# Will this change to a Trainium2 kernel pass its check?

The kernel runs 3 model parts in a row (cnx2, whispe, mpt1b) on the 8 cores of one Trainium2 chip. It is written with Tile and Bass and kept as a source tree under src/, which a build step joins into one file. The check builds it, runs it in the instruction-level simulator with the race detector on, and compares the outputs with a reference. The source before the change passes.

## The change

~~~diff
--- a/src/common/norm.py
+++ b/src/common/norm.py
@@ -11,7 +11,7 @@
     m = L.pool.mark(nc.gpsimd.tensor_tensor(rs[:], rs[:], power, ALU.pow))
     s.last(L.pool, rs, g.t["power"])
     return m
-def pair_norm(g, s, key, src, z, src_tensor, eps, after=(), keep=None):
+def pair_norm(g, s, key, src, z, src_tensor, eps, after=(), keep=None, meanwhile=None):
     t, L, nc = g.t, g.lanes, g.nc
     act, dve = L.act, L.dve
     st, mv, rs = (t[n + key] for n in ("st", "mv", "rs"))
@@ -26,7 +26,10 @@
         m_k = (act.mark(nc.scalar.copy(keep[:], src)),)
         s.done(m_k[0], keep, src_tensor)
     dve.wait(dve.mark(nc.vector.bn_aggr(mv[:], st[:])))
-    dve.wait(inverse_deviation(g, s, rs, mv[:, 1:2], eps, t["power"][:, 0:1]), *m_k)
+    m_r = inverse_deviation(g, s, rs, mv[:, 1:2], eps, t["power"][:, 0:1])
+    if meanwhile:
+        meanwhile()
+    dve.wait(m_r, *m_k)
     m = dve.mark(nc.vector.tensor_scalar(z[:], src if keep is None else keep[:], mv[:, 0:1], rs[:, 0:1], ALU.subtract, ALU.mult))
     s.done(m, st, mv, rs, z, src_tensor, *([keep] if m_k else []))
     return m, m_k
--- a/src/common/transpose.py
+++ b/src/common/transpose.py
@@ -4,7 +4,7 @@
 def pair_blocks(c):
     return 64, [(128 * (2 * c + j), [(128 * j + 64 * h, 2 * j + h, 4 * h + 2 * c + j) for h in range(2)]) for j in range(2)]
 def to_channels(g, s, z, blocks, banks, sets, after, chunks=(0, 1), holds=None):
-    t, L, nc = g.t, g.lanes, g.nc
+    t, L, nc, marks = g.t, g.lanes, g.nc, []
     for c in chunks:
         lane = (L.dve, L.act)[c]
         width, parts = blocks(c)
@@ -25,8 +25,10 @@
                         m = nc.vector.tensor_scalar_mul(out, src, gk) if bk is None else nc.vector.tensor_scalar(out, src, gk, bk, ALU.mult, ALU.add)
                     else:
                         m = nc.scalar.mul(out, src, gk) if bk is None else nc.scalar.activation(out, src, ACT.Identity, bias=bk, scale=gk)
-            s.done(lane.mark(m), *(holds or [outs[c]]), banks[c], cols)
+            marks.append(lane.mark(m))
+            s.done(marks[-1], *(holds or [outs[c]]), banks[c], cols)
     s.last(L.pe, z, t["ident"], *(banks[c] for c in chunks))
+    return marks
 def columns(g, s, rows, n, bank, cols):
     t, L, nc = g.t, g.lanes, g.nc
     ps = bank[:].bitcast(BF)
--- a/src/mpt1b/fold.py
+++ b/src/mpt1b/fold.py
@@ -1,8 +1,8 @@
 from src.common.consts import ALU
-def fold(g, s, n, alone):
+def fold(g, s, n, alone=False, tiles=range(8)):
     t, L, nc = g.t, g.lanes, g.nc
     w, cols = t[f"w{n}3"], t["cols3"]
-    for k in range(8):
+    for k in tiles:
         if alone:
             first = L.dve.mark(nc.vector.tensor_scalar_mul(w[:, k, :], w[:, k, :], cols[:, k:k + 1]))
         else:
--- a/src/mpt1b/plan.py
+++ b/src/mpt1b/plan.py
@@ -13,7 +13,7 @@
     "S3": ("s1", 4352, [128, 128], F32), "T3": ("s1", 4864, [128, 129], F32), "P3": ("s1", 5408, [128, 128], BF),
     "D3": ("s1", 5920, [128, 128], BF), "mix3": ("s1", 6176, [128, 128], BF), "pT3": ("s1", 11584, [128, 2, 64, 2], BF),
     "o3": ("s1", 6432, [128, 128], BF), "y1r": ("s1", 6944, [128, 1024], BF), "y2": ("s1", 8992, [128, 1024], BF),
-    "rows3": ("const", 7424, [16, 128], BF), "mx3": ("s1", 11520, [128, 1], F32), "sm3": ("s1", 11552, [128, 1], F32),
+    "rows3": ("const", 7424, [16, 128], BF), "mxT": ("s1", 11520, [128, 1], F32), "smT": ("s1", 11552, [128, 1], F32),
 }
 ARRIVALS = ("rmix3", "ry2")
 
--- a/src/mpt1b/scores.py
+++ b/src/mpt1b/scores.py
@@ -4,7 +4,7 @@
 def scores(g, s, b_s, b_t):
     t, L, nc = g.t, g.lanes, g.nc
     pe, act, dve, pool = L.all
-    S, T, P, D, mx, sm = (t[n] for n in ("S3", "T3", "P3", "D3", "mx3", "sm3"))
+    S, T, P, D, mx, sm = (t[n] for n in ("S3", "T3", "P3", "D3", "mxT", "smT"))
     caches = [t[f"KT{c}"] for c in range(8)]
     for h in range(2):
         for b in range(64):
--- a/src/schedule.py
+++ b/src/schedule.py
@@ -49,19 +49,19 @@
         fold(g, s)
         columns(g, s, t["rows2"], config2.N_COLS, b[0], t["cols2"])
     st.issue("load.residual", load1.residual(g), queue=g.nc.scalar)
-    st.issue("load.K0", g.K[:4], after=[t["h12"]])
+    st.issue("load.K0", g.K[:4] + load2.qkv_weights(g), after=[t["h12"]])
     consts.selections(g.nc, t, L)
     qkv3.slope_bias(g)
     with L.section("cnx2.up") as s:
         mix3.clear_weights(g, s)
         grn.sizes(g, s, up(g, s))
     grn.send(g)
+    st.issue("load.wq", g.w3[:1] + g.K[4:6])
     with L.section("cnx2.gap2") as s:
         flip(g, s, 0)
         flip(g, s, 1)
         columns(g, s, t["rows3"], 16, b[1], t["cols3"])
-        warm(g, s, 4, b[7], t["wup1a"])
-    st.issue("load.qkv", load2.qkv_weights(g) + g.K[4:6], after=[t["allp1"]])
+        warm(g, s, 4, b[7], t["wdn1"])
     for c in range(3):
         with L.section(f"cnx2.down{c}") as s:
             ready = None
@@ -70,7 +70,7 @@
                 act_table(g, ACT.Exp)
             down1.down(g, s, c, ready)
         down1.send(g, c)
-    st.issue("load.K6", g.K[6:] + g.wo2[:1], sent=[t["yp12"]])
+    st.issue("load.K6", g.K[6:7], sent=[t["yp12"]])
     with L.section("cnx2.owned") as s:
         down1.down(g, s, 3, only=0)
         m = merge(g, s, False, b[6])
@@ -89,8 +89,9 @@
         down1.down(g, s, 3, only=1, ring="down1 rest")
         for c in range(2, 7):
             flip(g, s, c)
+        fold3(g, s, "q")
     down1.send(g, 3)
-    st.issue("load.o2", g.wo2[1:], sent=[t["hs2b"]])
+    st.issue("load.o2", g.wo2, sent=[t["hs2b"]])
     a = g.attention = Attention(g)
     with L.section("whispe.first") as s:
         m_q, m_k, m_v = qkv(g, s)
@@ -99,56 +100,80 @@
         a.soft(s, 0)
         a.scores(s, 1)
         a.scores(s, 2, m_v)
-        a.weigh(s, 0)
+        a.norm(s, 0)
+        a.turn(s, 0)
         a.largest(s, 1)
         a.value(s, 0, m_v)
         a.keep(s, 0)
     a.send_first()
     g.root.collect("y0", t["y0"], 4)
-    st.issue("load.w3", g.mlp2 + g.w3, after=[t["rmixA"]])
+    st.issue("load.w3", g.mlp2 + g.w3[1:2] + g.K[7:] + g.w3[2:], after=[t["rmixA"]])
 def first_rows(g):
     t, b, st, L, a = g.t, g.banks, g.stream, g.lanes, g.attention
     with L.section("whispe.attend") as s:
         a.soft(s, 1)
         a.largest(s, 2)
         a.scores(s, 3)
-        for q in range(1, 7):
+        for q in (1, 2):
+            a.norm(s, q)
+            a.turn(s, q)
             a.soft(s, q + 1)
-            a.weigh(s, q)
-            if q < 6:
-                a.largest(s, q + 2)
-            if q > 1:
-                a.value(s, q - 1)
-            if q < 5:
-                a.scores(s, q + 3)
-            if q > 2:
-                a.keep(s, q - 2)
-            if q == 4:
-                m_o = oproj(g, s, True, b[0])
-        m_z, m_k = pair_norm(g, s, "_A", b[0][:], t["zA"], b[0], config2.EPS, [m_o], keep=t["x2A"])
+            a.largest(s, q + 2)
+            if q == 1:
+                a.scores(s, 4)
+        a.value(s, 1)
+        m_o = oproj(g, s, True, b[0])
+        a.soft(s, 4)
+        a.norm(s, 3)
+        a.norm(s, 4)
+        a.turn(s, 3)
+        a.scores(s, 5)
+        m_z, m_k = pair_norm(g, s, "_A", b[0][:], t["zA"], b[0], config2.EPS, [m_o], keep=t["x2A"], meanwhile=lambda: a.largest(s, 5))
+        a.value(s, 2)
+        a.turn(s, 4)
+        a.soft(s, 5)
+        a.scores(s, 6)
+        a.keep(s, 1)
+        a.largest(s, 6)
+        m_h = to_channels(g, s, t["zA"], pair_blocks, (b[0], b[2]), [((t["hAa"], t["hAb"]), t["cols2"], config2.COL_GM, config2.COL_BM)], ([m_z, *m_k], [m_z, a.marks["exp", 5]]))
+        a.scores(s, 7)
+        a.soft(s, 6)
+        a.largest(s, 7)
+        a.soft(s, 7)
         act_table(g, ACT.Gelu_apprx_tanh)
-        a.weigh(s, 7)
+        a.norm(s, 5)
+        a.norm(s, 6)
+        a.value(s, 3)
+        a.keep(s, 2)
+        a.norm(s, 7)
+        m = mlp_first.up(g, s, b[0], m_h)
+        a.turn(s, 5)
+        a.value(s, 4)
+        a.turn(s, 6)
+        a.keep(s, 3)
+        a.keep(s, 4)
+        mlp_first.down(g, s, b[2:4], m, a.marks["exp", 7], a.marks["exp", 6])
+    mlp_first.send(g)
+    with L.section("whispe.attend2") as s:
+        a.value(s, 5)
+        a.turn(s, 7)
         a.value(s, 6)
         a.keep(s, 5)
-        to_channels(g, s, t["zA"], pair_blocks, (b[0], b[2]), [((t["hAa"], t["hAb"]), t["cols2"], config2.COL_GM, config2.COL_BM)], ([m_z, *m_k], [m_z, a.marks["exp", 5]]))
         a.value(s, 7)
         a.keep(s, 6)
         a.keep(s, 7)
     a.send()
-    with L.section("whispe.mlpA") as s:
-        fold3(g, s, "q", True)
-        mlp_first.up_down(g, s, b[0], b[2:4])
-    mlp_first.send(g)
     st.issue("load.V0", g.V[:2], after=[t["rypAb"]])
 def own_rows(g):
     t, b, st, L = g.t, g.banks, g.stream, g.lanes
     with L.section("whispe.owned") as s:
-        fold3(g, s, "k", False)
-        oproj(g, s, False, b[4])
+        fold3(g, s, "k", tiles=range(4))
         mlp_first.owned(g, s, b[0])
     mlp_first.send_owned(g)
     with L.section("whispe.normB") as s:
-        m, _ = pair_norm(g, s, "_B", b[4][:], t["zB"], b[4], config2.EPS, keep=t["x2B"])
+        fold3(g, s, "k", tiles=range(4, 8))
+        m = oproj(g, s, False, b[4])
+        m, _ = pair_norm(g, s, "_B", b[4][:], t["zB"], b[4], config2.EPS, [m], keep=t["x2B"])
         merge(g, s, True, b[7])
         to_mlp = t["zB"], pair_blocks, (b[5], b[6]), [((t["hsBa"], t["hsBb"]), t["cols2"], config2.COL_GM, config2.COL_BM)], ([m], [m])
         to_channels(g, s, *to_mlp, chunks=(0,))
@@ -169,7 +194,7 @@
         qkv3.queries(g, s, b[0], m)
     g.root.collect("y0B", t["y0B"], 4)
     with L.section("mpt1b.scores") as s:
-        m_w = fold3(g, s, "v", False)
+        m_w = fold3(g, s, "v")
         m = scores(g, s, b[1], b[2])
         m = *m, qkv3.values(g, s, b[3], m_w)
         act_table(g, ACT.Gelu_apprx_tanh)
--- a/src/whispe/attend.py
+++ b/src/whispe/attend.py
@@ -1,13 +1,13 @@
 from src.common import softmax
 from src.common.consts import ALU, BF
 from src.common.order import Ring
-from src.whispe.config import COL_V
+from src.whispe.config import AHEAD, COL_V
 class Attention:
     def __init__(self, g):
         b, t = g.banks, g.t
         self.g, self.marks = g, {}
         self.score = Ring(b[3], b[4], b[2])
-        self.weight = Ring(*((t[f"P{i}"], t[f"mx{i}"], t[f"sm{i}"]) for i in range(2)))
+        self.weight = Ring(*((t[f"Pw{i}"], t[f"mx{i}"], t[f"sm{i}"]) for i in range(AHEAD)))
         self.turned = Ring((b[5], t["PT0"]), (b[6], t["PT1"]))
         self.out = Ring(b[7], b[1])
         self.slot = {}
@@ -31,16 +31,19 @@
         self.score.give(at, m)
         s.done(m, P, mx, sm, bank)
     def credit_of(self, q):
-        return [self.marks[k, q - 2] for k in ("norm", "T") if (k, q - 2) in self.marks]
-    def weigh(self, s, q):
+        return [self.marks[k, q - AHEAD] for k in ("norm", "T") if (k, q - AHEAD) in self.marks]
+    def norm(self, s, q):
+        dve = self.g.lanes.dve
+        at, (P, mx, sm) = self.slot["P", q]
+        softmax.inverse(self.g, sm, self.marks["exp", q])
+        m = self.marks["norm", q] = dve.mark(self.g.nc.vector.tensor_scalar_mul(P[:], P[:], sm[:, 0:1]))
+        s.done(m, P, sm)
+    def turn(self, s, q):
         t, L, nc = self.g.t, self.g.lanes, self.g.nc
         pe, act, dve, pool = L.all
         at, (P, mx, sm) = self.slot["P", q]
-        softmax.inverse(self.g, sm, self.marks["exp", q])
-        m = self.marks["norm", q] = dve.mark(nc.vector.tensor_scalar_mul(P[:], P[:], sm[:, 0:1]))
-        s.done(m, P, sm)
         turn, (bank, PT) = self.slot["PT", q] = self.turned.take(pe)
-        pe.wait(m)
+        pe.wait(self.marks["norm", q])
         ps = bank[:].bitcast(BF)
         for k in range(4):
             m = nc.tensor.transpose(ps[:, k * 128:(k + 1) * 128], P[:, k * 128:(k + 1) * 128], t["ident"][:])
--- a/src/whispe/config.py
+++ b/src/whispe/config.py
@@ -1,5 +1,6 @@
 EPS = 1e-5
 SCALE = 0.125
+AHEAD = 4
 CHUNKS = ((0, 1), (2,), (3,))
 COL_GA, COL_BA, COL_GM, COL_BM, COL_Q, COL_K, COL_V, COL_UP = 0, 8, 16, 24, 32, 33, 34, 35
 COL_UP1, COL_GRN1 = 39, 43
--- a/src/whispe/mlp_first.py
+++ b/src/whispe/mlp_first.py
@@ -1,17 +1,23 @@
 from src.common.consts import ACT, ALU
 from src.whispe.config import ROW_UP, tile_of
-def up_down(g, s, b_up, downs):
+def up(g, s, bank, after):
     t, L, nc = g.t, g.lanes, g.nc
-    pe, act, dve, pool = L.all
+    L.pe.wait(*after)
     for m in range(4):
-        out, cols = b_up[:, 64 * m:64 * m + 64], slice(128 * m, 128 * m + 128)
+        out, cols = bank[:, 64 * m:64 * m + 64], slice(128 * m, 128 * m + 128)
         nc.tensor.matmul(out, t["brows"][:, cols], t["pick"][:, ROW_UP, :], start=True, stop=False)
         for kk in range(8):
             mm = nc.tensor.matmul(out, t["wup2"][:, tile_of(kk), cols], t["hA" + "ab"[kk // 4]][:, kk % 4, :], start=False, stop=(kk == 7))
-    act.wait(pe.mark(mm))
-    m = act.mark(nc.scalar.activation(t["hidA"][:].rearrange("p m q -> p (m q)"), b_up[:, :256], ACT.Gelu_apprx_tanh))
-    s.done(m, t["hidA"], b_up)
-    pe.wait(m)
+    mm = L.pe.mark(mm)
+    s.done(mm, *(t[n] for n in ("brows", "pick", "wup2", "hAa", "hAb")), bank)
+    L.act.wait(mm)
+    m = L.act.mark(nc.scalar.activation(t["hidA"][:].rearrange("p m q -> p (m q)"), bank[:, :256], ACT.Gelu_apprx_tanh))
+    s.done(m, t["hidA"], bank)
+    return m
+def down(g, s, downs, *after):
+    t, L, nc = g.t, g.lanes, g.nc
+    pe, act, dve, pool = L.all
+    pe.wait(*after)
     for c, (lane, copy) in enumerate(((dve, nc.vector.tensor_copy), (act, nc.scalar.copy))):
         for m in range(4):
             for h in range(2):
@@ -19,7 +25,7 @@
                 mm = nc.tensor.matmul(downs[c][64 * h:64 * h + 64, :256], t["hidA"][:, m, :], t["wdn2"][:, m, at:at + 256], start=(m == 0), stop=(m == 3))
         lane.wait(pe.mark(mm))
         s.done(lane.mark(copy(t["ypA" + "ab"[c]][:], downs[c][:, :256])), t["ypA" + "ab"[c]], downs[c])
-    s.last(pe, *(t[n] for n in ("brows", "pick", "wup2", "hAa", "hAb", "hidA", "wdn2")), b_up, *downs)
+    s.last(pe, t["hidA"], t["wdn2"], *downs)
 def send(g):
     t = g.t
     for c in "ab":
--- a/src/whispe/plan.py
+++ b/src/whispe/plan.py
@@ -14,7 +14,7 @@
     "z2": ("s2", 2048, [128, 512], BF), "zA": ("s2", 3072, [128, 512], BF), "zB": ("s2", 2048, [128, 512], BF),
     "hs2a": ("s2", 4096, [128, 4, 64], BF), "hs2b": ("s2", 4608, [128, 4, 64], BF),
     "qT": ("s2", 5120, [128, 512], BF), "kT": ("s2", 6144, [128, 512], BF), "v2": ("s2", 7168, [128, 4, 128], BF),
-    "P0": ("s2", 8192, [128, 512], BF), "P1": ("s2", 9216, [128, 512], BF),
+    **{f"Pw{i}": ("s2", at, [128, 512], BF) for i, at in enumerate((8192, 9216, 19072, 20096))},
     "PT0": ("s2", 10240, [128, 4, 128], BF), "PT1": ("s2", 11264, [128, 4, 128], BF),
     "mixA": ("s2", 12288, [128, 64], BF), "mixT": ("s2", 12416, [128, 8, 4, 16], BF), "x2A": ("s2", 13440, [128, 512], F32),
     "hAa": ("s2", 15488, [128, 4, 64], BF), "hAb": ("s2", 16000, [128, 4, 64], BF), "hidA": ("s2", 16512, [128, 4, 64], BF),
@@ -22,7 +22,7 @@
     "x2B": ("s2", 19072, [128, 512], F32), "hsBa": ("s2", 21120, [128, 4, 64], BF), "hsBb": ("s2", 21632, [128, 4, 64], BF),
     "y10": ("s2", 22144, [128, 512], BF), "y11": ("s2", 2048, [128, 512], BF),
     **{n: (*where, F32) for n, where in stats_plan(("_2", "_A", "_3", "_B"), "s2", 23168).items()},
-    **{n: ("s2", 23680 + 32 * i, [128, 1], F32) for i, n in enumerate(("mx0", "mx1", "sm0", "sm1"))},
+    **{f"{n}{2 * r + i}": (region, at + 64 * j + 32 * i, [128, 1], F32) for r, (region, at) in enumerate((("s2", 23680), ("s1", 12160))) for j, n in enumerate(("mx", "sm")) for i in range(2)},
 }
 ARRIVALS = ("h2a", "h2b", "hma", "hmb", "yA", "rmixA", "rmix", "rypAa", "rypAb", "rsA", "yr20", "yr21", "yr22")
 
~~~

## Review

The change adds attention tiles Pw2 and Pw3 at s2 offsets 19072 and 20096, where x2B is also placed. src/schedule.py holds the section order that most of the change rewrites. Which sections stand in lines 81 to 160, where the attention and first MLP rows are reordered by the change?

~~~text
$ cat -n src/schedule.py | sed -n '81,160p'
81	        to_channels(g, s, *to_whispe, chunks=(1,))
82	def enter_whispe(g):
83	    t, b, st, L = g.t, g.banks, g.stream, g.lanes
84	    for c in "ab":
85	        g.ex.gather(t["h2" + c][:], t["hs2" + c][:], "R p k c -> S p R k c", alone=(c == "b"))
86	    for h in range(2):
87	        g.ex.gather(t["yA"][:, h, :], t["y0"][64 * h:64 * h + 16, :], "R i c -> S (R i) c")
88	    with L.section("whispe.gap") as s:
89	        down1.down(g, s, 3, only=1, ring="down1 rest")
90	        for c in range(2, 7):
91	            flip(g, s, c)
92	    down1.send(g, 3)
93	    st.issue("load.o2", g.wo2[1:], sent=[t["hs2b"]])
94	    a = g.attention = Attention(g)
95	    with L.section("whispe.first") as s:
96	        m_q, m_k, m_v = qkv(g, s)
97	        a.scores(s, 0, m_q, m_k)
98	        a.largest(s, 0)
99	        a.soft(s, 0)
100	        a.scores(s, 1)
101	        a.scores(s, 2, m_v)
102	        a.weigh(s, 0)
103	        a.largest(s, 1)
104	        a.value(s, 0, m_v)
105	        a.keep(s, 0)
106	    a.send_first()
107	    g.root.collect("y0", t["y0"], 4)
108	    st.issue("load.w3", g.mlp2 + g.w3, after=[t["rmixA"]])
109	def first_rows(g):
110	    t, b, st, L, a = g.t, g.banks, g.stream, g.lanes, g.attention
111	    with L.section("whispe.attend") as s:
112	        a.soft(s, 1)
113	        a.largest(s, 2)
114	        a.scores(s, 3)
115	        for q in range(1, 7):
116	            a.soft(s, q + 1)
117	            a.weigh(s, q)
118	            if q < 6:
119	                a.largest(s, q + 2)
120	            if q > 1:
121	                a.value(s, q - 1)
122	            if q < 5:
123	                a.scores(s, q + 3)
124	            if q > 2:
125	                a.keep(s, q - 2)
126	            if q == 4:
127	                m_o = oproj(g, s, True, b[0])
128	        m_z, m_k = pair_norm(g, s, "_A", b[0][:], t["zA"], b[0], config2.EPS, [m_o], keep=t["x2A"])
129	        act_table(g, ACT.Gelu_apprx_tanh)
130	        a.weigh(s, 7)
131	        a.value(s, 6)
132	        a.keep(s, 5)
133	        to_channels(g, s, t["zA"], pair_blocks, (b[0], b[2]), [((t["hAa"], t["hAb"]), t["cols2"], config2.COL_GM, config2.COL_BM)], ([m_z, *m_k], [m_z, a.marks["exp", 5]]))
134	        a.value(s, 7)
135	        a.keep(s, 6)
136	        a.keep(s, 7)
137	    a.send()
138	    with L.section("whispe.mlpA") as s:
139	        fold3(g, s, "q", True)
140	        mlp_first.up_down(g, s, b[0], b[2:4])
141	    mlp_first.send(g)
142	    st.issue("load.V0", g.V[:2], after=[t["rypAb"]])
143	def own_rows(g):
144	    t, b, st, L = g.t, g.banks, g.stream, g.lanes
145	    with L.section("whispe.owned") as s:
146	        fold3(g, s, "k", False)
147	        oproj(g, s, False, b[4])
148	        mlp_first.owned(g, s, b[0])
149	    mlp_first.send_owned(g)
150	    with L.section("whispe.normB") as s:
151	        m, _ = pair_norm(g, s, "_B", b[4][:], t["zB"], b[4], config2.EPS, keep=t["x2B"])
152	        merge(g, s, True, b[7])
153	        to_mlp = t["zB"], pair_blocks, (b[5], b[6]), [((t["hsBa"], t["hsBb"]), t["cols2"], config2.COL_GM, config2.COL_BM)], ([m], [m])
154	        to_channels(g, s, *to_mlp, chunks=(0,))
155	    with L.section("whispe.normB2") as s:
156	        to_channels(g, s, *to_mlp, chunks=(1,))
157	    for c in "ab":
158	        g.ex.gather(t["hm" + c][:], t["hsB" + c][:], "R p k c -> S p R k c")
159	    with L.section("mpt1b.gap") as s:
160	        act_table(g, ACT.Exp)
~~~

Lines 81 to 160 showed first_rows passing banks b[0] and b[2] to to_channels and b[0] and b[2:4] to mlp_first.up_down, and own_rows after it. Which waits do soft, value, keep and scores of src/whispe/attend.py take, and which tiles do they release?

~~~text
$ cat -n src/whispe/attend.py | sed -n '1,80p'
1	from src.common import softmax
2	from src.common.consts import ALU, BF
3	from src.common.order import Ring
4	from src.whispe.config import COL_V
5	class Attention:
6	    def __init__(self, g):
7	        b, t = g.banks, g.t
8	        self.g, self.marks = g, {}
9	        self.score = Ring(b[3], b[4], b[2])
10	        self.weight = Ring(*((t[f"P{i}"], t[f"mx{i}"], t[f"sm{i}"]) for i in range(2)))
11	        self.turned = Ring((b[5], t["PT0"]), (b[6], t["PT1"]))
12	        self.out = Ring(b[7], b[1])
13	        self.slot = {}
14	    def scores(self, s, q, *after):
15	        t, L, nc = self.g.t, self.g.lanes, self.g.nc
16	        at, bank = self.slot["S", q] = self.score.take(L.pe)
17	        L.pe.wait(*after)
18	        for h in range(2):
19	            hp = slice(64 * h, 64 * h + 64)
20	            m = nc.tensor.matmul(bank[hp, :], t["qT"][hp, 64 * q:64 * q + 64], t["kT"][hp, :], start=True, stop=True)
21	        m = self.marks["S", q] = L.pe.mark(m)
22	        s.done(m, t["qT"], t["kT"], bank)
23	    def largest(self, s, q):
24	        at, (P, mx, sm) = self.slot["P", q] = self.weight.take(self.g.lanes.dve)
25	        bank = self.slot["S", q][1]
26	        m = self.marks["max", q] = softmax.largest(self.g, mx, bank[:], self.marks["S", q])
27	        s.done(m, mx, bank)
28	    def soft(self, s, q):
29	        (at, bank), (_, (P, mx, sm)) = self.slot["S", q], self.slot["P", q]
30	        m = self.marks["exp", q] = softmax.exponentials(self.g, P, bank[:], mx, sm, self.marks["max", q], *self.credit_of(q))
31	        self.score.give(at, m)
32	        s.done(m, P, mx, sm, bank)
33	    def credit_of(self, q):
34	        return [self.marks[k, q - 2] for k in ("norm", "T") if (k, q - 2) in self.marks]
35	    def weigh(self, s, q):
36	        t, L, nc = self.g.t, self.g.lanes, self.g.nc
37	        pe, act, dve, pool = L.all
38	        at, (P, mx, sm) = self.slot["P", q]
39	        softmax.inverse(self.g, sm, self.marks["exp", q])
40	        m = self.marks["norm", q] = dve.mark(nc.vector.tensor_scalar_mul(P[:], P[:], sm[:, 0:1]))
41	        s.done(m, P, sm)
42	        turn, (bank, PT) = self.slot["PT", q] = self.turned.take(pe)
43	        pe.wait(m)
44	        ps = bank[:].bitcast(BF)
45	        for k in range(4):
46	            m = nc.tensor.transpose(ps[:, k * 128:(k + 1) * 128], P[:, k * 128:(k + 1) * 128], t["ident"][:])
47	        m = self.marks["T", q] = pe.mark(m)
48	        self.weight.give(at, self.marks["exp", q])
49	        s.done(m, P, t["ident"], bank)
50	        act.wait(m, *([self.marks["PV", q - 2]] if ("PV", q - 2) in self.marks else []))
51	        m = self.marks["PT", q] = act.mark(nc.scalar.copy(PT[:].rearrange("p k q -> p (k q)"), ps[:, :512]))
52	        self.turned.give(turn, m)
53	        s.done(m, PT, bank)
54	    def value(self, s, q, *after):
55	        t, L, nc = self.g.t, self.g.lanes, self.g.nc
56	        PT = self.slot["PT", q][1][1]
57	        at, out = self.slot["O", q] = self.out.take(L.pe)
58	        L.pe.wait(self.marks["PT", q], *after)
59	        for h in range(2):
60	            hp = slice(64 * h, 64 * h + 64)
61	            for k in range(4):
62	                m = nc.tensor.matmul(out[hp, :64], t["v2"][:, k, hp], PT[:, k, hp], start=(k == 0), stop=(k == 3))
63	        m = self.marks["PV", q] = L.pe.mark(m)
64	        s.done(m, PT, t["v2"], out)
65	    def keep(self, s, q):
66	        t, L, nc = self.g.t, self.g.lanes, self.g.nc
67	        (at, out), bias = self.slot["O", q], t["cols2"][:, COL_V:COL_V + 1]
68	        L.dve.wait(self.marks["PV", q])
69	        if q == 0:
70	            s.done(L.dve.mark(nc.vector.tensor_scalar(t["mixA"][:], out[:, :64], bias, None, ALU.add)), t["mixA"])
71	        dst = t["mixT"][:, 4 * (q % 2):4 * (q % 2) + 4, q // 2, :]
72	        m = L.dve.mark(nc.vector.tensor_scalar(dst, out[:, :64].rearrange("p (r i) -> p r i", i=16), bias, None, ALU.add))
73	        self.out.give(at, m)
74	        s.done(m, t["mixT"], out, t["cols2"])
75	    def send_first(self):
76	        t = self.g.t
77	        self.g.ex.gather(t["rmixA"][:], t["mixA"][:], "R p q -> S p R q", alone=True)
78	    def send(self):
79	        t = self.g.t
80	        self.g.ex.scatter(t["rmix"][:], t["mixT"][:].rearrange("p s t i -> p (s t i)"), "R p (S c) -> S p R c")
~~~

In src/whispe/attend.py soft waits on the norm and T marks of line 34, weigh, whose second half becomes turn in the change, copies PT after PV of q-2 (line 50), and keep gives the out ring (line 73). How do Ring.take, Ring.give, marks and waits in src/common/order.py count, and do they merge or skip waits?

~~~text
$ cat -n src/common/order.py | sed -n '1,59p'
1	from contextlib import contextmanager
2	class Lane:
3	    def __init__(self, tc, engine, name):
4	        self.engine, self.sem, self.n, self.base = engine, tc.alloc_semaphore(name), 0, 0
5	    def mark(self, inst):
6	        inst.then_inc(self.sem, 1)
7	        self.n += 1
8	        return self, self.n
9	    def wait(self, *marks):
10	        need = {}
11	        for lane, n in marks:
12	            need[lane] = max(n, need.get(lane, 0))
13	        for lane, n in need.items():
14	            if n > lane.base:
15	                self.engine.wait_ge(lane.sem, n - lane.base)
16	class Ring:
17	    def __init__(self, *slots):
18	        self.slots, self.credits, self.n = slots, [()] * len(slots), 0
19	    def take(self, lane):
20	        at = self.n % len(self.slots)
21	        self.n += 1
22	        lane.wait(*self.credits[at])
23	        return at, self.slots[at]
24	    def give(self, at, *marks):
25	        self.credits[at] = marks
26	class Section:
27	    def __init__(self, settled):
28	        self.table, self.tail, self.settled, self.read = {}, [], settled, {}
29	    def done(self, mark, *tensors):
30	        lane, n = mark
31	        self.read.update({id(t): t for t in tensors if id(t) in self.settled})
32	        tensors = [t for t in tensors if id(t) not in self.settled]
33	        if tensors:
34	            self.table.setdefault((lane.sem, n - lane.base), []).extend(t[:] for t in tensors)
35	    def last(self, lane, *tensors):
36	        self.tail.append((lane, tensors))
37	class Lanes:
38	    def __init__(self, tc):
39	        nc = tc.nc
40	        self.tc = tc
41	        self.pe, self.act, self.dve, self.pool = (
42	            Lane(tc, e, n) for e, n in ((nc.tensor, "pe"), (nc.scalar, "act"), (nc.vector, "dve"), (nc.gpsimd, "pool")))
43	        self.all = (self.pe, self.act, self.dve, self.pool)
44	        self.settled = set()
45	    def settle(self, *tensors):
46	        self.settled |= {id(t) for t in tensors}
47	    @contextmanager
48	    def section(self, name):
49	        s = Section(self.settled)
50	        with self.tc.tile_critical(name=name, done=s.table):
51	            yield s
52	            for lane, tensors in s.tail:
53	                s.done((lane, lane.n), *tensors)
54	            used = [lane for lane in self.all if lane.n > lane.base]
55	            for lane in used:
56	                s.table.setdefault((lane.sem, lane.n - lane.base), [])
57	            s.table.setdefault((used[0].sem, 1), []).extend(t[:] for t in s.read.values())
58	        for lane in self.all:
59	            lane.base = lane.n
~~~

src/common/order.py showed that one semaphore per Lane is counted from lane.base, and that Lanes.section hands the table that Section fills to tile_critical as done, so order inside a section is by hand. Hazards to decide: s1 12160 and s2 19072 sharing, K and w3 load order, b[0] and b[2] reuse. What is placed in s1 and s2?

~~~text
$ grep -rnE '"(s1|s2)"|in stats_plan|def stats_plan' src
src/mpt1b/plan.py:10:    "z3": ("s1", 0, [128, 512], BF),
src/mpt1b/plan.py:11:    "h3a": ("s1", 1024, [128, 4, 64], BF), "h3b": ("s1", 1536, [128, 4, 64], BF),
src/mpt1b/plan.py:12:    "qT3": ("s1", 3072, [128, 128], BF), "prod3": ("s1", 3328, [128, 128], F32), "vT3": ("s1", 3840, [128, 128], F32),
src/mpt1b/plan.py:13:    "S3": ("s1", 4352, [128, 128], F32), "T3": ("s1", 4864, [128, 129], F32), "P3": ("s1", 5408, [128, 128], BF),
src/mpt1b/plan.py:14:    "D3": ("s1", 5920, [128, 128], BF), "mix3": ("s1", 6176, [128, 128], BF), "pT3": ("s1", 11584, [128, 2, 64, 2], BF),
src/mpt1b/plan.py:15:    "o3": ("s1", 6432, [128, 128], BF), "y1r": ("s1", 6944, [128, 1024], BF), "y2": ("s1", 8992, [128, 1024], BF),
src/mpt1b/plan.py:16:    "rows3": ("const", 7424, [16, 128], BF), "mx3": ("s1", 11520, [128, 1], F32), "sm3": ("s1", 11552, [128, 1], F32),
src/cnx2/plan.py:9:    "xT0": ("s1", 0, [128, 4, 102], BF), "xT1": ("s1", 832, [128, 4, 102], BF), "z1": ("s1", 1664, [96, 1024], BF),
src/cnx2/plan.py:10:    "hs1": ("s1", 3712, [128, OWN // ROWS, 8, ROWS], BF),
src/cnx2/plan.py:11:    "xr1": ("s1", 5248, [96, 1024], BF), "ls1": ("s1", 7296, [128, 1024], BF),
src/cnx2/plan.py:12:    "rows1": ("s1", 9344, [72, 128], BF), "move": ("s1", 9600, [128, 102], BF), "move32": ("s1", 11040, [128, 102], F32),
src/cnx2/plan.py:13:    "junk1": ("s1", 9856, [128, 256], BF),
src/cnx2/plan.py:14:    "st1": ("s1", 10624, [96, 2, 6], F32), "mv1": ("s1", 10688, [96, 2], F32), "rs1": ("s1", 10720, [96, 1], F32),
src/cnx2/plan.py:15:    "nm1": ("s1", 10752, [96, 1], F32), "sq1": ("s1", 12096, [128, 12], F32), "size1": ("s1", 10816, [128, 4], F32),
src/cnx2/plan.py:16:    "part1": ("s1", 10848, [128, 1], F32), "allp1": ("s1", 10880, [128, 8], F32), "tot1": ("s1", 10912, [128, 4], F32),
src/cnx2/plan.py:17:    "inv1": ("s1", 10944, [128, 1], F32), "sc1": ("s1", 10976, [128, 4], F32), "gs1": ("s1", 11008, [128, 4], F32),
src/cnx2/plan.py:18:    "y0": ("s2", 0, [128, 512], BF), "y0B": ("s2", 1024, [64, 512], BF),
src/common/norm.py:2:def stats_plan(names, region, at):
src/common/arena.py:14:    ("s1", 12544),
src/common/arena.py:15:    ("s2", 23808),
src/whispe/plan.py:13:    "rows2": ("s1", 12288, [48, 128], BF),
src/whispe/plan.py:14:    "z2": ("s2", 2048, [128, 512], BF), "zA": ("s2", 3072, [128, 512], BF), "zB": ("s2", 2048, [128, 512], BF),
src/whispe/plan.py:15:    "hs2a": ("s2", 4096, [128, 4, 64], BF), "hs2b": ("s2", 4608, [128, 4, 64], BF),
src/whispe/plan.py:16:    "qT": ("s2", 5120, [128, 512], BF), "kT": ("s2", 6144, [128, 512], BF), "v2": ("s2", 7168, [128, 4, 128], BF),
src/whispe/plan.py:17:    "P0": ("s2", 8192, [128, 512], BF), "P1": ("s2", 9216, [128, 512], BF),
src/whispe/plan.py:18:    "PT0": ("s2", 10240, [128, 4, 128], BF), "PT1": ("s2", 11264, [128, 4, 128], BF),
src/whispe/plan.py:19:    "mixA": ("s2", 12288, [128, 64], BF), "mixT": ("s2", 12416, [128, 8, 4, 16], BF), "x2A": ("s2", 13440, [128, 512], F32),
src/whispe/plan.py:20:    "hAa": ("s2", 15488, [128, 4, 64], BF), "hAb": ("s2", 16000, [128, 4, 64], BF), "hidA": ("s2", 16512, [128, 4, 64], BF),
src/whispe/plan.py:21:    "ypAa": ("s2", 17024, [128, 256], BF), "ypAb": ("s2", 17536, [128, 256], BF), "sA": ("s2", 17024, [16, 512], BF), "y1A": ("s2", 18048, [128, 512], BF),
src/whispe/plan.py:22:    "x2B": ("s2", 19072, [128, 512], F32), "hsBa": ("s2", 21120, [128, 4, 64], BF), "hsBb": ("s2", 21632, [128, 4, 64], BF),
src/whispe/plan.py:23:    "y10": ("s2", 22144, [128, 512], BF), "y11": ("s2", 2048, [128, 512], BF),
src/whispe/plan.py:24:    **{n: (*where, F32) for n, where in stats_plan(("_2", "_A", "_3", "_B"), "s2", 23168).items()},
src/whispe/plan.py:25:    **{n: ("s2", 23680 + 32 * i, [128, 1], F32) for i, n in enumerate(("mx0", "mx1", "sm0", "sm1"))},
~~~

Those lines place x2B at s2 19072 to 21120, exactly over Pw2 and Pw3. Placed sizes show sq1 at s1 12096 with 48 bytes, pT3 ending at 12096 and rows2 from 12288, so mx2 to sm3 at 12160 to 12260 share with none of those listed rows. The list of s1 and s2 rows covered those quoted regions; the weight regions were outside its pattern. Where are the weights and caches placed, that is, which plan rows use other regions?

~~~text
$ grep -rnE '\("(const|w[a-z0-9]*|k[a-z0-9]*|v[a-z0-9]*|[a-r][a-z0-9]*)", ?[0-9a-z]|alloc|\[f"|range\(' src
src/mpt1b/mix.py:8:    caches, pT = [t[f"V{c}"] for c in range(8)], t["pT3"]
src/mpt1b/mix.py:11:    for q in range(2):
src/mpt1b/mix.py:12:        for h in range(2):
src/mpt1b/mix.py:21:        m_p.append(lane.mark(copy(pT[hp, :, :, h], ps[hp, :128].rearrange("p (q b) -> p q b", q=2))))
src/mpt1b/mix.py:29:    for b in range(64):
src/mpt1b/mix.py:30:        for q in range(2):
src/mpt1b/mix.py:35:    by_head = lambda a: a.rearrange("p (h b) -> p h b", h=2)
src/mpt1b/mix.py:36:    m = dve.mark(nc.vector.tensor_tensor(by_head(t["mix3"][:]), by_head(t["vT3"][:]), b_m[:, :128].rearrange("p (b h) -> p h b", h=2), ALU.add))
src/mpt1b/plan.py:4:    **{f"K{c}": ("ks", 4096 * c, [128, PER, 2, 128], BF) for c in range(CHUNKS)},
src/mpt1b/plan.py:5:    **{f"V{c}": ("ks", 4096 * c, [128, PER, 2, 128], BF) for c in range(CHUNKS)},
src/mpt1b/plan.py:6:    **{f"KT{c}": ("kt", 4096 * c, [128, PER, 2, 2, 64], BF) for c in range(CHUNKS)},
src/mpt1b/plan.py:7:    "wq3": ("wa", 0, [128, 16, 256], BF), "wk3": ("wa", 8192, [128, 16, 256], BF), "wv3": ("d", 0, [128, 16, 256], BF),
src/mpt1b/plan.py:9:    "rmix3": ("h1", 8192, [128, 8, 128], BF), "ry2": ("hd", 0, [128, 8, 128], BF),
src/mpt1b/plan.py:16:    "rows3": ("const", 7424, [16, 128], BF), "mx3": ("s1", 11520, [128, 1], F32), "sm3": ("s1", 11552, [128, 1], F32),
src/mpt1b/fold.py:4:    w, cols = t[f"w{n}3"], t["cols3"]
src/mpt1b/fold.py:5:    for k in range(8):
src/mpt1b/cache.py:6:    K, KT, n = t[f"K{c}"], t[f"KT{c}"], PER // 2
src/mpt1b/cache.py:7:    for half in range(2):
src/mpt1b/cache.py:11:        blocks = ps.rearrange("p (b h q s) -> p b q h s", h=2, q=2, s=64)
src/mpt1b/cache.py:12:        for i in range(2 * n):
src/mpt1b/cache.py:17:        m = lane.mark(copy(KT[:, half * n:half * n + n, :, :, :].rearrange("p b h q s -> p (b h q s)"), ps))
src/mpt1b/scores.py:8:    caches = [t[f"KT{c}"] for c in range(8)]
src/mpt1b/scores.py:9:    for h in range(2):
src/mpt1b/scores.py:10:        for b in range(64):
src/mpt1b/scores.py:12:            m = nc.tensor.matmul(b_s[:, c:c + 1], caches[b // PER][:, b % PER, h, :, :].rearrange("p q s -> p (q s)"), t["qT3"][:, c:c + 1], start=True, stop=True)
src/mpt1b/scores.py:14:    for h in range(2):
src/mpt1b/load.py:4:    src = g.ins[f"mpt1b_{kind.lower()}_past"][:, :, :, :].rearrange("b h (s q) e -> (h s) b (q e)", q=2)
src/mpt1b/load.py:7:    for c in range(CHUNKS):
src/mpt1b/load.py:8:        dst = g.t[f"{kind}{c}"]
src/mpt1b/load.py:9:        loads.append((dst, [(dst[:, i:i + half, :, :].rearrange("p b q e -> p b (q e)"), src[:, c * PER + i:c * PER + i + half, :]) for i in (0, half)]))
src/mpt1b/load.py:13:    return [(t[f"w{n}3"], [(t[f"w{n}3"][:, k:k + 4, :], ins[f"mpt1b_w_{n}"][:, :].rearrange("(k p) n -> p k n", p=128)[:, k:k + 4, :]) for k in range(0, 16, 4)]) for n in "qkv"]
src/mpt1b/load.py:15:    src = g.ins["mpt1b_w_o"][:, :].rearrange("(k p) (q c) -> q p k c", p=128, q=2)[:, :, :, bass.ds(g.pid * OUT_COLS, OUT_COLS)]
src/mpt1b/load.py:16:    return [(g.t["wo3"], [(g.t["wo3"][:, k:k + 8, q, :], src[q][:, k:k + 8, :]) for k in (0, 8) for q in range(2)])]
src/mpt1b/load.py:19:    return [(t["rows3"], [(t["rows3"][:], ins["mpt1b_g_a"][:].rearrange("(k c) -> k c", c=128))]),
src/mpt1b/load.py:20:            (t["slope3"], [(t["slope3"][:], ins["mpt1b_slope"][:].rearrange("(a c) -> a c", a=1).to_broadcast([128, 2]))])]
src/mpt1b/qkv.py:7:    for q in range(2):
src/mpt1b/qkv.py:21:        marks.append(lane.mark(copy(out[:].rearrange("p k q -> p (k q)"), ps[:, :256])))
src/mpt1b/qkv.py:26:    for kk in range(8):
src/mpt1b/qkv.py:28:        m = g.nc.tensor.matmul(out, g.t[f"w{n}3"][:, tile_of(kk), 128 * h:128 * h + 128], src, start=(kk == 0), stop=(kk == 7))
src/mpt1b/qkv.py:34:        for h in range(2):
(179 lines in all)
~~~

Those rows place wq3 at wa 0 and wk3 at wa 8192, K0 to K7 across ks, and wv3 in d. Does a cnx2 weight share wa 0 to 8192 with wq3, or ks with the moved K loads?

~~~text
$ cat -n src/cnx2/plan.py | sed -n '1,20p'
1	from src.cnx2.config import CHUNKS, OWN, ROWS
2	from src.common.consts import BF, F32
3	PLAN = {
4	    "wup1a": ("wa", 0, [128, 4, 512], BF), "wup1b": ("wa", 4096, [128, 4, 512], BF), "wdn1": ("wa", 8192, [128, 4, 1024], BF),
5	    "xw": ("hd", 0, [124, 1024], BF), "hid1": ("hd", 2048, [128, 4, 768], BF),
6	    "diag": ("d", 0, [128, 56, 128], BF),
7	    **{f"{n}1{c}": (region, 2048 * tiles[0], [128, len(tiles), 1024], BF) for n, region in (("yp", "d"), ("yr", "yr")) for c, tiles in enumerate(CHUNKS)},
8	    **{f"h1{c}": ("h1", 4096 * c, [128, 8, 8, ROWS], BF) for c in range(OWN // ROWS)},
9	    "xT0": ("s1", 0, [128, 4, 102], BF), "xT1": ("s1", 832, [128, 4, 102], BF), "z1": ("s1", 1664, [96, 1024], BF),
10	    "hs1": ("s1", 3712, [128, OWN // ROWS, 8, ROWS], BF),
11	    "xr1": ("s1", 5248, [96, 1024], BF), "ls1": ("s1", 7296, [128, 1024], BF),
12	    "rows1": ("s1", 9344, [72, 128], BF), "move": ("s1", 9600, [128, 102], BF), "move32": ("s1", 11040, [128, 102], F32),
13	    "junk1": ("s1", 9856, [128, 256], BF),
14	    "st1": ("s1", 10624, [96, 2, 6], F32), "mv1": ("s1", 10688, [96, 2], F32), "rs1": ("s1", 10720, [96, 1], F32),
15	    "nm1": ("s1", 10752, [96, 1], F32), "sq1": ("s1", 12096, [128, 12], F32), "size1": ("s1", 10816, [128, 4], F32),
16	    "part1": ("s1", 10848, [128, 1], F32), "allp1": ("s1", 10880, [128, 8], F32), "tot1": ("s1", 10912, [128, 4], F32),
17	    "inv1": ("s1", 10944, [128, 1], F32), "sc1": ("s1", 10976, [128, 4], F32), "gs1": ("s1", 11008, [128, 4], F32),
18	    "y0": ("s2", 0, [128, 512], BF), "y0B": ("s2", 1024, [64, 512], BF),
19	}
20	ARRIVALS = (*(f"h1{c}" for c in range(OWN // ROWS)), "allp1", "yr10", "yr11", "yr12", "yr13")
~~~

Those lines place wq3 over wup1a and wup1b, wk3 over wdn1. The printed sources leave open what runs between bn_aggr and the subtraction of pair_norm, where the change inserts largest(5). Which engines and waits stand in pair_norm and inverse_deviation?

~~~text
$ cat -n src/common/norm.py | sed -n '1,32p'
1	from src.common.consts import ALU
2	def stats_plan(names, region, at):
3	    plan = {}
4	    for n in names:
5	        plan["st" + n], plan["mv" + n], plan["rs" + n] = (region, at, [128, 2, 6]), (region, at + 64, [128, 2]), (region, at + 96, [128, 1])
6	        at += 128
7	    return plan
8	def inverse_deviation(g, s, rs, var, eps, power):
9	    L, nc = g.lanes, g.nc
10	    L.pool.wait(L.dve.mark(nc.vector.tensor_scalar(rs[:], var, eps, None, ALU.add)))
11	    m = L.pool.mark(nc.gpsimd.tensor_tensor(rs[:], rs[:], power, ALU.pow))
12	    s.last(L.pool, rs, g.t["power"])
13	    return m
14	def pair_norm(g, s, key, src, z, src_tensor, eps, after=(), keep=None):
15	    t, L, nc = g.t, g.lanes, g.nc
16	    act, dve = L.act, L.dve
17	    st, mv, rs = (t[n + key] for n in ("st", "mv", "rs"))
18	    dve.wait(*after)
19	    m = dve.mark(nc.vector.bn_stats(st[:, 0, :], src))
20	    dve.wait(m)
21	    nc.vector.tensor_copy(st[0:64, 1, :], st[64:128, 0, :])
22	    dve.wait(dve.mark(nc.vector.tensor_copy(st[64:128, 1, :], st[0:64, 0, :])))
23	    m_k = ()
24	    if keep is not None:
25	        act.wait(m)
26	        m_k = (act.mark(nc.scalar.copy(keep[:], src)),)
27	        s.done(m_k[0], keep, src_tensor)
28	    dve.wait(dve.mark(nc.vector.bn_aggr(mv[:], st[:])))
29	    dve.wait(inverse_deviation(g, s, rs, mv[:, 1:2], eps, t["power"][:, 0:1]), *m_k)
30	    m = dve.mark(nc.vector.tensor_scalar(z[:], src if keep is None else keep[:], mv[:, 0:1], rs[:, 0:1], ALU.subtract, ALU.mult))
31	    s.done(m, st, mv, rs, z, src_tensor, *([keep] if m_k else []))
32	    return m, m_k
~~~

The schedule passes b[0] and b[2] to to_channels, and the change makes up wait on its returned marks. Do these marks cover each read of both banks and each write of hAa and hAb?

~~~text
$ cat -n src/common/transpose.py | sed -n '1,39p'
1	from src.common.consts import ACT, ALU, BF
2	def row_blocks(c, rows):
3	    return rows, [(128 * (4 * c + i), [(rows * i, i, 4 * c + i)]) for i in range(4)]
4	def pair_blocks(c):
5	    return 64, [(128 * (2 * c + j), [(128 * j + 64 * h, 2 * j + h, 4 * h + 2 * c + j) for h in range(2)]) for j in range(2)]
6	def to_channels(g, s, z, blocks, banks, sets, after, chunks=(0, 1), holds=None):
7	    t, L, nc = g.t, g.lanes, g.nc
8	    for c in chunks:
9	        lane = (L.dve, L.act)[c]
10	        width, parts = blocks(c)
11	        n, ps, m = z.shape[0], banks[c][:].bitcast(BF), None
12	        L.pe.wait(*after[c])
13	        for at, pieces in parts:
14	            first = pieces[0][0]
15	            m = nc.tensor.transpose(ps[:, first:first + n], z[:, at:at + 128], t["ident"][:n, :n])
16	        lane.wait(L.pe.mark(m))
17	        for outs, cols, gain, bias in sets:
18	            for _, pieces in parts:
19	                for off, place, k in pieces:
20	                    out, src, gk = outs[c][:, place], ps[:, off:off + width], cols[:, gain + k:gain + k + 1]
21	                    if len(out.shape) == 3:
22	                        src = src.rearrange("p (c i) -> p c i", i=out.shape[-1])
23	                    bk = None if bias is None else cols[:, bias + k:bias + k + 1]
24	                    if c == 0:
25	                        m = nc.vector.tensor_scalar_mul(out, src, gk) if bk is None else nc.vector.tensor_scalar(out, src, gk, bk, ALU.mult, ALU.add)
26	                    else:
27	                        m = nc.scalar.mul(out, src, gk) if bk is None else nc.scalar.activation(out, src, ACT.Identity, bias=bk, scale=gk)
28	            s.done(lane.mark(m), *(holds or [outs[c]]), banks[c], cols)
29	    s.last(L.pe, z, t["ident"], *(banks[c] for c in chunks))
30	def columns(g, s, rows, n, bank, cols):
31	    t, L, nc = g.t, g.lanes, g.nc
32	    ps = bank[:].bitcast(BF)
33	    m = L.pe.mark(nc.tensor.transpose(ps[:, :n], rows[:n, :], t["ident"][:n, :n]))
34	    s.done(m, rows, t["ident"], bank)
35	    L.dve.wait(m)
36	    m = L.dve.mark(nc.vector.tensor_copy(cols[:, :n], ps[:, :n]))
37	    s.done(m, bank, cols)
38	    L.settle(cols)
39	    return m
~~~

pow waits by mark; to_channels now returns both lanes' marks. The diff replaces wup1a with wdn1 in the warm call of cnx2.gap2, as wq3 now loads over wup1a. Which lines read or release wup1a, wup1b, wdn1 or the renamed mx3, sm3?

~~~text
$ grep -rnE 'wup1|wdn1|x2B|"P0"|"P1"|P\{i|mx3|sm3|mx\{|up_down|\.weigh\(|fold3|flip\(|def add_terms|return |"hd"|s\.done\(.*(w\[|w,|hid1)|cc\.|TileCollective' src
src/mpt1b/plan.py:9:    "rmix3": ("h1", 8192, [128, 8, 128], BF), "ry2": ("hd", 0, [128, 8, 128], BF),
src/mpt1b/plan.py:16:    "rows3": ("const", 7424, [16, 128], BF), "mx3": ("s1", 11520, [128, 1], F32), "sm3": ("s1", 11552, [128, 1], F32),
src/mpt1b/fold.py:12:    s.done(m, w, cols)
src/mpt1b/fold.py:14:        s.done(first, w, cols)
src/mpt1b/fold.py:15:    return m
src/mpt1b/cache.py:3:def flip(g, s, c, ring="flip", dve_too=True):
src/mpt1b/scores.py:7:    S, T, P, D, mx, sm = (t[n] for n in ("S3", "T3", "P3", "D3", "mx3", "sm3"))
src/mpt1b/scores.py:29:    s.done(m_w, P)
src/mpt1b/scores.py:31:    return m_w, m_d
src/mpt1b/load.py:10:    return loads
src/mpt1b/load.py:13:    return [(t[f"w{n}3"], [(t[f"w{n}3"][:, k:k + 4, :], ins[f"mpt1b_w_{n}"][:, :].rearrange("(k p) n -> p k n", p=128)[:, k:k + 4, :]) for k in range(0, 16, 4)]) for n in "qkv"]
src/mpt1b/load.py:16:    return [(g.t["wo3"], [(g.t["wo3"][:, k:k + 8, q, :], src[q][:, k:k + 8, :]) for k in (0, 8) for q in range(2)])]
src/mpt1b/load.py:19:    return [(t["rows3"], [(t["rows3"][:], ins["mpt1b_g_a"][:].rearrange("(k c) -> k c", c=128))]),
src/mpt1b/qkv.py:24:    return marks
src/mpt1b/qkv.py:29:    return m
src/mpt1b/qkv.py:51:    return m
src/main.py:15:    return {
src/cnx2/down.py:11:        m = tile_sums(g, s, lambda k: hid[:, k, at:at + 128], t["wdn1"], g.rings[ring], (t[f"yp1{c}"], n))
src/cnx2/down.py:12:        s.done(m, hid, t["wdn1"])
src/cnx2/norm.py:20:    return (m_0,), (m_1,)
src/cnx2/grn.py:35:        s.done(k_d, t["hid1"], sc)
src/cnx2/grn.py:36:        s.done(k_a, t["hid1"], sc)
src/cnx2/grn.py:38:    return ready
src/cnx2/merge.py:16:    return m
src/cnx2/plan.py:4:    "wup1a": ("wa", 0, [128, 4, 512], BF), "wup1b": ("wa", 4096, [128, 4, 512], BF), "wdn1": ("wa", 8192, [128, 4, 1024], BF),
src/cnx2/plan.py:5:    "xw": ("hd", 0, [124, 1024], BF), "hid1": ("hd", 2048, [128, 4, 768], BF),
src/cnx2/conv.py:16:    return marks.values()
src/cnx2/conv.py:49:    return m_bank
src/cnx2/fold.py:4:        nc.vector.tensor_mul(t["wdn1"][:, m, :], t["wdn1"][:, m, :], t["ls1"][:])
src/cnx2/fold.py:6:    s.done(m, t["wdn1"], t["brows"], t["ls1"])
src/cnx2/up.py:15:                mm = nc.tensor.matmul(bank[:, :n], t["wup1" + "ab"[k // 4]][:, k % 4, m * 128:(m + 1) * 128], h1[:, :, k, :], start=(k == 0), stop=(k == 7))
src/cnx2/up.py:22:    s.last(pe, t["wup1a"], t["wup1b"], *(t[f"h1{c}"] for c in range(OWN // ROWS)), *b)
src/cnx2/up.py:25:    return m_q
src/cnx2/load.py:4:    return [(t["move32"], [(t["move32"][:, :], g.moves[bass.ds(pid, 1), :, :].rearrange("a i j -> (a i) j"))]),
src/cnx2/load.py:12:    return [(t["rows1"], parts)]
src/cnx2/load.py:15:    return [(t[n], [(t[n][:, k:k + 2, :], up[:, at + k:at + k + 2, :]) for k in (0, 2)]) for n, at in (("wup1a", 0), ("wup1b", 4))]
src/cnx2/load.py:19:    return [(t["wdn1"], [(t["wdn1"][:, k, :], down[:, k, :]) for k in range(4)]), (t["ls1"], [(t["ls1"][:], ls)])]
src/cnx2/load.py:22:    return [(t["xr1"], [(t["xr1"][16 * k:16 * k + 16, :], own[k]) for k in range(6)])]
src/schedule.py:14:from src.mpt1b.fold import fold as fold3
src/schedule.py:48:        warm(g, s, 14, b[7], t["wup1a"])
(105 lines in all)
~~~

The capped grep showed up.py line 22 releasing wup1a and wup1b, down.py line 12 releasing wdn1, and no use of the old mx3 names beyond plan and scores; it did not show all callers. Where is K7 flipped?

~~~text
$ cat -n src/schedule.py | sed -n '156,204p'
156	        to_channels(g, s, *to_mlp, chunks=(1,))
157	    for c in "ab":
158	        g.ex.gather(t["hm" + c][:], t["hsB" + c][:], "R p k c -> S p R k c")
159	    with L.section("mpt1b.gap") as s:
160	        act_table(g, ACT.Exp)
161	        flip(g, s, 7, ring="late", dve_too=False)
162	    st.issue("load.V2", g.V[2:] + load3.out_weights(g), after=[t["hmb"]])
163	def next_token(g):
164	    t, b, L = g.t, g.banks, g.lanes
165	    with L.section("mpt1b.queries") as s:
166	        m = mlp_first.total(g, s)
167	        m, _ = pair_norm(g, s, "_3", t["y1A"][:], t["z3"], t["y1A"], config3.EPS, [m])
168	        m = qkv3.channels(g, s, b[1:3], [m])
169	        qkv3.queries(g, s, b[0], m)
170	    g.root.collect("y0B", t["y0B"], 4)
171	    with L.section("mpt1b.scores") as s:
172	        m_w = fold3(g, s, "v", False)
173	        m = scores(g, s, b[1], b[2])
174	        m = *m, qkv3.values(g, s, b[3], m_w)
175	        act_table(g, ACT.Gelu_apprx_tanh)
176	        for n, bank in enumerate((b[4], b[5], b[7], b[1])):
177	            if n == 3:
178	                L.pe.wait(*m)
179	            mlp.up(g, s, n, bank)
180	        mix3.mix(g, s, b[0], b[2], b[6], m)
181	    mix3.send(g)
182	    for n in ("y0", "y0B"):
183	        g.root.store(n, g.outs[0], t["rmix3"])
184	    with L.section("whispe.down0") as s:
185	        mlp.down(g, s, 0)
186	    mlp.send(g, 0)
187	    for c in (1, 2):
188	        with L.section(f"whispe.down{c}") as s:
189	            mlp.down(g, s, c)
190	        mlp.send(g, c)
191	def end(g):
192	    t, b, L = g.t, g.banks, g.lanes
193	    with L.section("mpt1b.project") as s:
194	        out3.residual(g, s, (b[1], b[3]))
195	        out3.project(g, s, b[0])
196	    out3.send(g)
197	    for c in range(2):
198	        with L.section(f"whispe.total{c}") as s:
199	            mlp.total(g, s, c, b[6])
200	        g.root.gather(f"y1{c}", t[f"y1{c}"])
201	        g.root.store_gathered(f"y1{c}", g.outs[1])
202	    with L.section("mpt1b.finish") as s:
203	        out3.finish(g, s)
204	    out3.store(g)
~~~

K7 is flipped in mpt1b.gap at line 161, behind load.w3. src/common/root.py, src/mpt1b/cache.py and src/whispe/qkv.py stay unread. Does the changed kernel pass?

## Verdict

1. The change deepens the softmax ring to four, reorders first_rows, moves the first MLP ahead of value(5) to value(7) and moves loads, folds and sends.
2. Memory: Pw2 and Pw3 take s2 19072 to 21120, which is x2B; x2B is written in whispe.normB, a later section, and done lists P. mx2 to sm3 take s1 12160 to 12260, between sq1 or pT3 (ending 12144 and 12096) and rows2 (12288).
3. Rings: largest(4) to largest(7) each follow turn(q-4), which gives the credit; soft(q) waits for norm and T of q-4. turn(q) follows value(q-2), so line 50 finds PV. keep(q-2) precedes value(q), and soft(q-3) precedes scores(q).
4. Banks: up rewrites b[0] after m_h, both lanes' marks; down takes b[2] after m_h and b[3] after exp 6, which follows max 6.
5. largest(5) inside pair_norm needs scores(5), queued on PE before; no engine order found closes a cycle.
6. wq3 overlies wup1a and wup1b, released by up.py line 22; the warm call of cnx2.gap2 now reads wdn1. K7 is flipped in mpt1b.gap, after load.w3.
7. Heaviest risk: rings and banks in step 3 and 4; closed. Unread root.py remains open, weighed as unlikely to fail.

Forecast: passes.

## The check

~~~text
tile_stack_cnx2_whispe_mpt1b.py: 40 modules, 1370 lines
Relative error of output 0 in the simulator: 2.859e-03
Relative error of output 1 in the simulator: 4.538e-03
Relative error of output 2 in the simulator: 5.964e-03
1 passed
~~~

## What the pass rests on

The run passed with relative errors 2.859e-03, 4.538e-03 and 5.964e-03. The first MLP now shares a section with its input transpose, so Tile no longer orders them. Does the PE wait on the to_channels marks at the head of mlp_first.up carry that order?

The wait in mlp_first.up guards two things that the former section edge before whispe.mlpA ordered: the reads of hAa and hAb that DVE and ACT write in to_channels, and the overwrite of bank b[0] that DVE still reads. Ahead of up on PE, scores(7) waits for exp 4 and value(3) for PT 3 and keep(1), all marked before those copies. Without the wait the first matmul of up should write b[0] with nothing ordering it behind the DVE reads, and the race detector should likely report it.

~~~diff
--- a/src/whispe/mlp_first.py
+++ b/src/whispe/mlp_first.py
@@ -2,7 +2,6 @@
 from src.whispe.config import ROW_UP, tile_of
 def up(g, s, bank, after):
     t, L, nc = g.t, g.lanes, g.nc
-    L.pe.wait(*after)
     for m in range(4):
         out, cols = bank[:, 64 * m:64 * m + 64], slice(128 * m, 128 * m + 128)
         nc.tensor.matmul(out, t["brows"][:, cols], t["pick"][:, ROW_UP, :], start=True, stop=False)
~~~

Data race: RaceCondition in the simulator, likely between a PE matmul of mlp_first.up writing bank b[0] and a DVE tensor_scalar of to_channels reading it, or on hAa or hAb.

~~~text
tile_stack_cnx2_whispe_mpt1b.py: 40 modules, 1369 lines
E   concourse.bass_interp.WorkerFailure: Worker process crashed during simulation: 1 (exit code 1), 2 (exit code 1), 3 (exit code 1), 5 (exit code 1), 6 (exit code 1), 7 (exit code 1), 8 (exit code 1)
E   Worker 1 raised RuntimeError: Attempt to read data for sbuf tensor timed_kernel/hAa_194 (id: 107) accessed memory that's uninitialized [len(self.mem_ids) = 188]
E   caused by RuntimeError: in instruction I-1933: OpDebugInfo(OpDebugInfoData { op_name: None, tensorizer_id: None, filename: Some("tile_stack_cnx2_whispe_mpt1b.py"), lineno: Some(954), bass_funcname: Some("whispe_mlp_first__up"), kernel_name: Some("test_tile_stack_cnx2_whispe_mpt1b:timed_kernel"), 
E   (The other workers' errors are in this exception's `raised`, and on stderr.)
1 failed
~~~

## Why

The change puts mlp_first.up into section whispe.attend, with the to_channels call that fills hAa by DVE and hAb by ACT. to_channels now returns the marks of both lanes, and up makes PE wait on them before its matmuls. The changed kernel passed; with that wait alone removed, worker 1 stopped in whispe_mlp_first__up on an uninitialized read of hAa. These runs do not isolate hAb, the order on b[0], the four-slot softmax ring or the moved loads and sends.

The try's forecast slipped in naming a RaceCondition: the printed message is the uninitialized read, which is not the race detector's.

The up matmuls held in a later section than the copies, and in the same section behind their marks; in the same section without that wait they failed.

Read before the verdict: src/schedule.py:81-160, src/whispe/attend.py:1-80, src/common/order.py:1-59, src/cnx2/plan.py:1-20, src/common/norm.py:1-32, src/common/transpose.py:1-39, src/schedule.py:156-204.
